# Will this change to a Trainium2 kernel pass its check?

The kernel runs 3 model parts in a row (ast, sdxl, stablelm) on the 8 cores of one Trainium2 chip. It is written with Tile and Bass and kept as a source tree under src/, which a build step joins into one file. The check builds it, runs it in the instruction-level simulator with the race detector on, and compares the outputs with a reference. The source before the change passes.

## The change

~~~diff
--- a/src/common/attend.py
+++ b/src/common/attend.py
@@ -66,6 +66,7 @@
                 self.row(0, 0)
             else:
                 rest.step(name)
+        scores(2)
         self.block(0, 0, 0)
         self.row(0, 1)
         self.block(0, 0, 1)
@@ -78,9 +79,8 @@
         scores(2)
         self.block(0, 2, 0)
         meanwhile()
-        scores(2)
         self.block(0, 2, 1)
-        meanwhile()
+        scores(2)
         self.row(1)
         scores(2)
         for u in range(1, last):
@@ -278,7 +278,7 @@
             ins = nc.tensor.transpose(out[:, tb * P : (tb + 1) * P], mixn.ap[:, tb, :], k.ident[:])
         m = k.pe.tick(ins)
         mixn.give(k.pe)
-        self.place(u, m, out, slice(0, UNIT), self.turn_bank, u >= self.last - 2)
+        self.place(u, m, out, slice(0, UNIT), self.turn_bank, u >= self.last - 1)
         self.after_unit(u)
     def block_turn(self, blocks, bank, done):
         k, nc, u = self.k, self.k.nc, self.last
--- a/src/common/qkv.py
+++ b/src/common/qkv.py
@@ -21,7 +21,8 @@
             own(k, p, s, banks)
             spread(k, p, slots[0], [(tally, mark) for _, tally, mark in p.h_ready])
             continue
-        k.warm(s.warm, k.arena.banks[7])
+        if got != "die_b":
+            k.warm(s.warm, k.arena.banks[5])
         tally, mark = p.got[got]
         tally.wait(T, mark)
         spread(k, p, slots[0], [(tally, mark)])
@@ -62,9 +63,9 @@
     if slot == 0:
         ready = [*ready, k.exchange.left("sum")]
     for tally, mark in ready:
-        tally.wait(k.nc.vector, mark)
-    k.dve.tick(k.nc.vector.tensor_copy(p.h_flat[:, :, slot * OWN : (slot + 1) * OWN], p.hTq[:, slot]))
-    p.flat_mark = k.dve.at
+        tally.wait(k.nc.gpsimd, mark)
+    k.pool.tick(k.nc.gpsimd.tensor_copy(p.h_flat[:, :, slot * OWN : (slot + 1) * OWN], p.hTq[:, slot]))
+    p.flat_mark = k.pool.at
 def block(k, p, s, b, slots, bank):
     w = k.stream.use(f"{s.layer}_kq")
     a, z = slots[0], slots[-1] + 1
@@ -114,7 +115,7 @@
         units, bank, w = s.heads.units, k.arena.banks[s.v_banks[n]], k.stream.use(f"{s.layer}_v")
         out, middle = bank.ap[:, : units * HEAD], s.chunks // 2
         if half == 0:
-            k.dve.wait(nc.tensor, p.flat_mark)
+            k.pool.wait(nc.tensor, p.flat_mark)
             bank.claim(nc.tensor)
         for c in range(middle * half, s.chunks if half else middle):
             h = p.h_flat[:, c, n * P : (n + 1) * P]
--- a/src/sdxl/self_attention.py
+++ b/src/sdxl/self_attention.py
@@ -18,8 +18,8 @@
     share(k, p, norm, y0, lambda: k.warm(11, k.arena.banks[1]), buffer=p.hTq)
     p.ones = zero_row(k, p.Q)
     k.warm(1, k.arena.banks[5])
-    k.stream.window(13, k.exchange.left("die_b"))
     kqv(k, p, Split("sdxl", HEADS, CHUNKS, BANKS, START, LATER))
+    k.stream.window(13, k.exchange.left("k"))
 def out(k, p, y0):
     nc, ex = k.nc, k.exchange
     bias, banks = p.wide_of("b_o"), k.arena.banks[0:4]
~~~

## Review

The diff moves the flat copy in qkv.py to the gpsimd engine, changes warm banks, moves the stream window and reorders attend.py. What do the first 80 lines of src/common/qkv.py show of who writes p.h_flat and what p.flat_mark covers?

~~~text
$ cat -n src/common/qkv.py | sed -n '1,80p'
1	from src.common.dims import ACTF, ALU, DIE, HEAD, OWN, P, UNIT
2	from src.common.heads import far_plan
3	GROUPS = (((0,), None), ((1,), "pair_a"), ((2,), "die_a"), ((3,), "die_b"))
4	V_CHUNKS = 3
5	class Split:
6	    def __init__(self, layer, heads, chunks, banks, start, later=(), q_on_act=False, bias=None, warm=0):
7	        self.layer, self.heads, self.chunks, self.bias, self.warm, units = layer, heads, chunks, bias, warm, heads.units
8	        self.kq_banks, self.v_banks, self.half_banks = banks
9	        self.start, self.later, self.q_on_act = start, later, q_on_act
10	        self.contents = [("k", u) for u in range(units)] + [("q", u) for u in range(units)]
11	        self.k_blocks = (units + 1) // 2
12	def kqv(k, p, s, hooks={}):
13	    units, ex, T, pool = s.heads.units, k.exchange, k.nc.tensor, k.nc.gpsimd
14	    p.q_marks = {}
15	    p.got.pop("v", None)
16	    banks = [k.arena.banks[i] for i in s.kq_banks]
17	    for slots, got in GROUPS:
18	        if got in hooks:
19	            hooks[got]()
20	        if not got:
21	            own(k, p, s, banks)
22	            spread(k, p, slots[0], [(tally, mark) for _, tally, mark in p.h_ready])
23	            continue
24	        k.warm(s.warm, k.arena.banks[7])
25	        tally, mark = p.got[got]
26	        tally.wait(T, mark)
27	        spread(k, p, slots[0], [(tally, mark)])
28	        last = slots is GROUPS[-1][0]
29	        if last:
30	            for eng in (k.nc.vector, k.nc.scalar):
31	                for sent in map(ex.sent, ("k0", "k")):
32	                    sent.wait(eng, sent.at)
33	        for b in range(s.k_blocks):
34	            mark = block(k, p, s, b, slots, banks[b])
35	            if not last:
36	                continue
37	            evacuate(k, p, s, b, banks[b], mark)
38	            if b == 0:
39	                if "past" in p.got:
40	                    tally, mark = p.got["past"]
41	                    tally.wait(pool, mark)
42	                send(k, p, "k0", far_plan(slice(0, 1), K=p.K), (k.dve,))
43	    p.k_marks = [(k.dve, k.dve.at), (k.act, k.act.at)]
44	    send(k, p, "k", far_plan(slice(1, units), K=p.K))
45	    p.rest = Rest(k, p, s, banks)
46	def send(k, p, name, plan, tallies=None):
47	    for tally in tallies or (k.dve, k.act):
48	        tally.wait(k.nc.gpsimd, tally.at)
49	    k.exchange.send(name, plan, distances=(DIE,))
50	    p.got[name] = k.exchange.got(name)
51	def own(k, p, s, banks):
52	    T, last = k.nc.tensor, len(p.h_ready) - 1
53	    for n, (c, tally, mark) in enumerate(p.h_ready):
54	        tally.wait(T, mark)
55	        w = k.stream.use_chunk(f"{s.layer}_kq", c)
56	        for b, bank in enumerate(banks):
57	            if n == 0:
58	                bank.claim(T)
59	            ins = T.matmul(bank.ap[:, :OWN], lhsT=w[:, b * P : (b + 1) * P], rhs=p.hTq[:, 0, c, :], start=n == 0, stop=n == last)
60	    k.pe.tick(ins)
61	def spread(k, p, slot, ready):
62	    if slot == 0:
63	        ready = [*ready, k.exchange.left("sum")]
64	    for tally, mark in ready:
65	        tally.wait(k.nc.vector, mark)
66	    k.dve.tick(k.nc.vector.tensor_copy(p.h_flat[:, :, slot * OWN : (slot + 1) * OWN], p.hTq[:, slot]))
67	    p.flat_mark = k.dve.at
68	def block(k, p, s, b, slots, bank):
69	    w = k.stream.use(f"{s.layer}_kq")
70	    a, z = slots[0], slots[-1] + 1
71	    out = bank.ap[:, a * OWN : z * OWN].rearrange("p (s t) -> p s t", t=OWN)
72	    for c in range(s.chunks):
73	        ins = k.nc.tensor.matmul(out, lhsT=w[:, c, b * P : (b + 1) * P], rhs=p.hTq[:, a:z, c, :], start=c == 0, stop=c == s.chunks - 1)
74	    return k.pe.tick(ins)
75	def evacuate(k, p, s, b, bank, mark, engines=None):
76	    nc = k.nc
77	    for side, (eng, tally) in enumerate(engines or ((nc.vector, k.dve), (nc.scalar, k.act))):
78	        name, u = s.contents[2 * b + side]
79	        rows = slice(side * HEAD, (side + 1) * HEAD)
80	        k.pe.wait(eng, mark)
~~~

Lines 61-67 show spread copying p.hTq into p.h_flat on vector, with p.flat_mark as its last mark; the readers were not in these lines. What do lines 80 to 150 show of the readers of p.h_flat and of the Rest class that attend.py steps?

~~~text
$ cat -n src/common/qkv.py | sed -n '80,155p'
80	        k.pe.wait(eng, mark)
81	        dst = p.K[0:HEAD, 0, u, :] if name == "k" else p.Q[0:HEAD, u * UNIT : (u + 1) * UNIT]
82	        src, bias = bank.ap[rows, :UNIT], s.bias(b)[rows] if s.bias else None
83	        if eng is nc.vector:
84	            tally.tick(nc.vector.tensor_copy(dst, src) if bias is None else nc.vector.tensor_scalar(dst, src, bias, None, ALU.add))
85	        else:
86	            tally.tick(nc.scalar.copy(dst, src) if bias is None else nc.scalar.activation(dst, src, ACTF.Identity, bias=bias))
87	        if name == "q":
88	            p.q_marks[u] = tally, tally.at
89	        bank.give(tally)
90	class Rest:
91	    def __init__(self, k, p, s, banks):
92	        self.k, self.p, self.s = k, p, s
93	        self.blocks = list(zip(range(s.k_blocks, s.heads.units), banks[s.k_blocks :]))
94	        self.halves = [(n, half) for n in range(V_CHUNKS) for half in range(2)]
95	        self.v_left = k.exchange.left("v")
96	        self.on_sent = None
97	    def step(self, name):
98	        if name == "q":
99	            self.queries()
100	        else:
101	            self.values()
102	        if not (self.blocks or self.halves):
103	            self.p.h_pair_read = (self.k.pe, self.k.pe.at)
104	    def queries(self):
105	        k, s = self.k, self.s
106	        b, bank = self.blocks.pop(0)
107	        mark = block(k, self.p, s, b, range(1, DIE), bank)
108	        evacuate(k, self.p, s, b, bank, mark, 2 * ((k.nc.scalar, k.act) if s.q_on_act else (k.nc.vector, k.dve),))
109	        if not self.blocks:
110	            k.stream.release(f"{s.layer}_kq", mark)
111	    def values(self):
112	        k, p, s, nc = self.k, self.p, self.s, self.k.nc
113	        n, half = self.halves.pop(0)
114	        units, bank, w = s.heads.units, k.arena.banks[s.v_banks[n]], k.stream.use(f"{s.layer}_v")
115	        out, middle = bank.ap[:, : units * HEAD], s.chunks // 2
116	        if half == 0:
117	            k.dve.wait(nc.tensor, p.flat_mark)
118	            bank.claim(nc.tensor)
119	        for c in range(middle * half, s.chunks if half else middle):
120	            h = p.h_flat[:, c, n * P : (n + 1) * P]
121	            ins = nc.tensor.matmul(out, lhsT=h, rhs=w[:, c, :], start=c == 0, stop=c == s.chunks - 1)
122	        if half == 0:
123	            return
124	        k.pe.wait(nc.scalar, k.pe.tick(ins))
125	        self.v_left[0].wait(nc.scalar, self.v_left[1])
126	        k.act.tick(nc.scalar.copy(p.V[:, 0, n, 0:units, 0:HEAD], out.rearrange("p (u e) -> p u e", u=units)))
127	        bank.give(k.act)
128	        k.act.wait(nc.gpsimd, k.act.at)
129	        k.exchange.send("v", far_plan(slice(0, units), V=p.V, chunk=n), distances=(DIE,))
130	        if not self.halves:
131	            k.stream.release(f"{s.layer}_v")
132	            p.v_marks = [(k.act, k.act.at)]
133	            p.got["v"] = k.exchange.got("v")
134	            self.on_sent()
~~~

Line 117 waits with the dve tally on p.flat_mark and line 120 reads h_flat on the PE; the give in line 89 releases banks by tally. What does attend.py show of the order of scores, blocks, rest steps and turn_bank?

~~~text
$ cat -n src/common/attend.py | sed -n '1,80p'
1	from src.common.dims import ACTF, ALU, AXIS, BF16, DIE, HEAD, P, SCALE, UNIT
2	from src.common.heads import mix_plan
3	from src.common.tally import Slot
4	def attend(k, p, heads, windows, after_v=None, gelu=True, v_bias=None):
5	    ex, nc = k.exchange, k.nc
6	    att = Attention(k, heads, p)
7	    k.stream.ahead = 3
8	    def v_sent():
9	        k.stream.window(windows[0], ex.left("v"))
10	        if after_v:
11	            after_v()
12	    def after_unit(u):
13	        ex.drain("k0", "k", "v")
14	        for tally in (k.act, k.dve):
15	            tally.wait(nc.gpsimd, tally.at)
16	        last = u == heads.units - 1
17	        ex.send(heads.arrival(u), mix_plan(heads, u, p.mixT, p.mix_in), distances=range(DIE))
18	        if u == 0:
19	            k.stream.window(windows[1], (k.pe, k.pe.at + 8))
20	        if last:
21	            n = ex.sent("past").at // 8
22	            ex.send("past", lambda me, to: [(k.ident[:32, 0:1], k.token[:, n : n + 1])], distances=(DIE,))
23	            p.got["past"] = ex.got("past")
24	    ready = [(k.pool, p.ones), *p.k_marks]
25	    for eng in (nc.scalar, nc.vector):
26	        for name in heads.arrivals():
27	            ex.sent(name).wait(eng, ex.sent(name).at)
28	    p.rest.on_sent = v_sent
29	    att.run(ready, p, after_unit, v_bias)
30	    for name in heads.arrivals():
31	        p.got[name] = ex.got(name)
32	    if gelu:
33	        nc.scalar.preload_act_table(ACTF.Gelu_apprx_tanh)
34	class Attention:
35	    def __init__(self, k, heads, p):
36	        self.k, self.h = k, heads
37	        self.Q, self.K, self.V, self.mixT, self.PT, self.mixn = p.Q, p.K, p.V, p.mixT, p.PT, p.mixn
38	        b = k.arena.banks
39	        self.s_banks, self.t_banks, self.a_bank, self.r_bank = b[0:4], b[4:6], b[6], b[7]
40	        self.turn_bank = Slot(self.r_bank.ap[:HEAD])
41	        self.turn_bank.credits = list(self.r_bank.credits)
42	        self.nm2, self.nmb, self.recs = p.maxima
43	        self.maxima, self.rows, self.row_read, self.t_marks, self.norm_marks = {}, {}, {}, {}, {}
44	        self.scored = self.exps = 0
45	    def run(self, ready, p, after_unit, v_bias):
46	        self.p, self.far_k, self.after_unit, self.v_bias = p, (p.got["k0"], p.got["k"]), after_unit, v_bias
47	        self.q_marks, rest = p.q_marks, p.rest
48	        last = self.last = self.h.units - 1
49	        steps = [(u, tb, half) for u in range(1, last + 1) for tb in range(3) for half in range(2)]
50	        later = list(rest.s.later)
51	        def meanwhile():
52	            if later:
53	                for name in later.pop(0):
54	                    rest.step(name)
55	        def scores(n=1):
56	            for step in steps[:n]:
57	                self.score(*step)
58	            del steps[:n]
59	        for name in rest.s.start:
60	            if name in ("own", "far"):
61	                for tally, mark in ready:
62	                    tally.wait(self.k.nc.tensor, mark)
63	                for tb in range(3):
64	                    self.half(tb, int(name == "far"))
65	            elif name == "row":
66	                self.row(0, 0)
67	            else:
68	                rest.step(name)
69	        self.block(0, 0, 0)
70	        self.row(0, 1)
71	        self.block(0, 0, 1)
72	        meanwhile()
73	        scores(2)
74	        self.block(0, 1, 0)
75	        self.row(0, 2)
76	        self.block(0, 1, 1)
77	        meanwhile()
78	        scores(2)
79	        self.block(0, 2, 0)
80	        meanwhile()
~~~

The diff changes the second part of attend.py in lines 81-83 and 281: what do lines 80 to 159 show of the calls of row, block and meanwhile?

~~~text
$ cat -n src/common/attend.py | sed -n '80,159p'
80	        meanwhile()
81	        scores(2)
82	        self.block(0, 2, 1)
83	        meanwhile()
84	        self.row(1)
85	        scores(2)
86	        for u in range(1, last):
87	            first = u == 1
88	            self.chunk(u, 0)
89	            scores()
90	            self.before_last(u - 1)
91	            self.chunk(u, 1)
92	            if not first:
93	                self.finish(u - 1)
94	            scores()
95	            self.chunk(u, 2)
96	            if first:
97	                self.block_values(0, 0, self.a_bank)
98	            scores()
99	            self.chunk(u, 3)
100	            if first:
101	                self.block_values(0, 1, self.a_bank)
102	            scores()
103	            self.chunk(u, 4)
104	            if first:
105	                self.finish(0)
106	            scores()
107	            if not first:
108	                self.values(u, 0)
109	                self.values(u, 1)
110	            self.row(u + 1)
111	            self.chunk(u, 5)
112	            if first:
113	                self.values(u, 0)
114	                self.values(u, 1)
115	            self.values(u, 2)
116	            self.turn(u - 1)
117	            self.values(u, 3)
118	            scores()
119	        self.block(last, 0, 0)
120	        self.before_last(last - 1)
121	        self.block(last, 0, 1)
122	        self.finish(last - 1)
123	        self.block(last, 1, 0)
124	        self.block_values(last, 0, self.s_banks[0])
125	        self.block(last, 1, 1)
126	        self.turn(last - 1)
127	        self.block(last, 2, 0)
128	        self.block_values(last, 1, self.s_banks[1])
129	        self.block(last, 2, 1)
130	        self.block_values(last, 2, self.s_banks[2])
131	        self.block_turn((0, 1), self.turn_bank, False)
132	        self.block_turn((2,), self.s_banks[3], True)
133	        self.r_bank.credits += self.turn_bank.credits
134	    def query(self, u, tb):
135	        tally, mark = self.q_marks[u]
136	        tally.wait(self.k.nc.tensor, mark)
137	        return self.Q[:, u * UNIT + tb * P : u * UNIT + (tb + 1) * P]
138	    def half(self, tb, half):
139	        k, nc = self.k, self.k.nc
140	        bank = k.arena.banks[self.p.rest.s.half_banks[tb]]
141	        if half == 1:
142	            self.far_k[0][0].wait(nc.tensor, self.far_k[0][1])
143	        q = self.query(0, tb)
144	        bank.claim(nc.tensor)
145	        k.pe.wait(nc.vector, k.pe.tick(nc.tensor.matmul(bank.ap[:, :UNIT], lhsT=q, rhs=self.K[:, half, 0, :], start=True, stop=True)))
146	        k.dve.tick(nc.vector.tensor_reduce(self.nm2[:, 0, tb, half : half + 1], bank.ap[:, :UNIT], axis=AXIS.X, op=ALU.max, negate=True))
147	        bank.give(k.dve)
148	        if half == 1:
149	            k.dve.wait(nc.vector, k.dve.at)
150	            nm = self.nm2[:, 0, tb]
151	            self.maxima[0, tb] = k.dve.tick(nc.vector.tensor_tensor(self.nmb[:, 0, tb : tb + 1], nm[:, 0:1], nm[:, 1:2], op=ALU.min))
152	    def score(self, u, tb, half):
153	        k, nc = self.k, self.k.nc
154	        self.scored += half == 0
155	        first = 2 * ((self.scored + 1) % 2)
156	        pair, q = self.s_banks[first : first + 2], self.query(u, tb)
157	        pair[half].claim(nc.tensor)
158	        if half == 1:
159	            self.far_k[1][0].wait(nc.tensor, self.far_k[1][1])
~~~

Lines 45-85 show four meanwhile calls and four scores(2) calls before the loop of line 86; the change leaves three and five. What do lines 159 to 235 show of score, row, block and chunk, and of the pairs of banks behind them?

~~~text
$ cat -n src/common/attend.py | sed -n '159,236p'
159	            self.far_k[1][0].wait(nc.tensor, self.far_k[1][1])
160	        ins = nc.tensor.matmul(pair[half].ap[:, :UNIT], lhsT=q, rhs=self.K[:, half, u, :], start=True, stop=True)
161	        if half == 0:
162	            return
163	        k.pe.wait(nc.vector, k.pe.tick(ins))
164	        if u >= 2:
165	            k.pe.wait(nc.vector, self.row_read[u - 2])
166	        src = k.arena.psum[:, first : first + 2, :UNIT]
167	        self.maxima[u, tb] = k.dve.tick(nc.vector.tensor_reduce(self.nmb[:, u % 2, tb : tb + 1], src, axis=AXIS.XY, op=ALU.max, negate=True))
168	        for bank in pair:
169	            bank.give(k.dve)
170	    def row(self, u, block=None):
171	        k, nc = self.k, self.k.nc
172	        blocks = range(3) if block is None else (block,)
173	        k.dve.wait(nc.tensor, self.maxima[u, blocks[-1]])
174	        self.r_bank.claim(nc.tensor)
175	        out = self.r_bank.ap[HEAD : HEAD + 1]
176	        for tb in blocks:
177	            ins = nc.tensor.matmul(out[:, tb * P : (tb + 1) * P], lhsT=self.nmb[:, u % 2, tb : tb + 1], rhs=k.ident[:], start=True, stop=True)
178	        self.row_read[u] = k.pe.tick(ins)
179	        k.pe.wait(nc.scalar, k.pe.at)
180	        a, z = blocks[0] * P, (blocks[-1] + 1) * P
181	        m = k.act.tick(nc.scalar.copy(self.Q[HEAD : HEAD + 1, u * UNIT + a : u * UNIT + z], out[:, a:z]))
182	        for tb in blocks:
183	            self.rows[u, tb] = m
184	        self.r_bank.give(k.act)
185	    def keys(self, u, c):
186	        half, c = divmod(c, 3)
187	        return self.K[:, half, u, c * P : (c + 1) * P]
188	    def exp_bank(self):
189	        self.exps += 1
190	        bank = self.t_banks[self.exps % 2]
191	        bank.claim(self.k.nc.tensor)
192	        return bank
193	    def exp(self, step, ins, bank, src, dst):
194	        k, nc, u = self.k, self.k.nc, step[0]
195	        k.pe.wait(nc.scalar, k.pe.tick(ins))
196	        self.PT[u % 2].claim(nc.scalar)
197	        self.t_marks[step] = k.act.tick(nc.scalar.activation(dst, src, ACTF.Exp, scale=SCALE))
198	        bank.give(k.act)
199	    def chunk(self, u, c):
200	        k, nc = self.k, self.k.nc
201	        k.act.wait(nc.tensor, self.rows[u, 2])
202	        bank = self.exp_bank()
203	        ins = nc.tensor.matmul(bank.ap[:, :UNIT], lhsT=self.keys(u, c), rhs=self.Q[:, u * UNIT : (u + 1) * UNIT], start=True, stop=True)
204	        self.exp((u, c), ins, bank, bank.ap[:, :UNIT], self.PT[u % 2].ap[:, c, :])
205	    def block(self, u, tb, half):
206	        k, nc = self.k, self.k.nc
207	        k.act.wait(nc.tensor, self.rows[u, tb])
208	        bank, q = self.exp_bank(), self.query(u, tb)
209	        for c in range(3):
210	            ins = nc.tensor.matmul(bank.ap[:, c * P : (c + 1) * P], lhsT=self.keys(u, 3 * half + c), rhs=q, start=True, stop=True)
211	        src = bank.ap[:, :UNIT].rearrange("p (c n) -> p c n", c=3)
212	        self.exp((u, tb, half), ins, bank, src, self.PT[u % 2].ap[:, 3 * half : 3 * half + 3, tb * P : (tb + 1) * P])
213	    def wait_values(self, far):
214	        for tally, mark in self.p.v_marks:
215	            tally.wait(self.k.nc.tensor, mark)
216	        if far:
217	            tally, mark = self.p.got["v"]
218	            tally.wait(self.k.nc.tensor, mark)
219	    def sum(self, u, tb, c, out, start, stop):
220	        lhsT, v = self.PT[u % 2].ap[:, c, tb * P : (tb + 1) * P], self.V[:, c // 3, c % 3, u, : HEAD + 1]
221	        return self.k.nc.tensor.matmul(out, lhsT=lhsT, rhs=v, start=start, stop=stop, skip_group_check=True)
222	    def values(self, u, c):
223	        k, n = self.k, HEAD + 1
224	        if c == 0:
225	            self.a_bank.claim(k.nc.tensor)
226	        k.act.wait(k.nc.tensor, self.t_marks[u, c])
227	        for tb in range(3):
228	            ins = self.sum(u, tb, c, self.a_bank.ap[:, tb * n : (tb + 1) * n], (c, tb) == (0, 0), c == 5)
229	        if c == 5:
230	            self.summed(u, ins)
231	    def block_values(self, u, tb, bank):
232	        k, n = self.k, HEAD + 1
233	        col = tb * n if u == 0 else 0
234	        if u or tb == 0:
235	            bank.claim(k.nc.tensor)
236	        for half in range(2):
~~~

The remaining part of attend.py holds the place call that the change alters. What do lines 236 to 315 show of place, turn, block_turn and before_last, and of what the last argument of place selects?

~~~text
$ cat -n src/common/attend.py | sed -n '236,315p'
236	        for half in range(2):
237	            self.wait_values(half == 1)
238	            k.act.wait(k.nc.tensor, self.t_marks[u, tb, half])
239	            for c in range(3 * half, 3 * half + 3):
240	                ins = self.sum(u, tb, c, bank.ap[:, col : col + n], c == 0, c == 5)
241	        if u == 0 and tb == 2:
242	            self.summed(u, ins)
243	        elif u:
244	            m = k.pe.tick(ins)
245	            if tb == 2:
246	                self.PT[u % 2].give(k.pe)
247	            self.divide(u, m, bank, slice(tb, tb + 1))
248	    def summed(self, u, ins):
249	        m = self.k.pe.tick(ins)
250	        self.PT[u % 2].give(self.k.pe)
251	        self.divide(u, m, self.a_bank, slice(0, 3))
252	    def before_last(self, u):
253	        if u:
254	            self.values(u, 4)
255	    def finish(self, u):
256	        if u:
257	            self.values(u, 5)
258	        else:
259	            self.block_values(0, 2, self.a_bank)
260	    def divide(self, u, mark, bank, blocks):
261	        k, nc, count = self.k, self.k.nc, blocks.stop - blocks.start
262	        k.pe.wait(nc.vector, mark)
263	        sums = bank.ap[:, : count * (HEAD + 1)].rearrange("t (b n) -> t b n", b=count)
264	        rec = self.recs[:, u % 2, blocks]
265	        k.dve.wait(nc.vector, k.dve.tick(nc.vector.reciprocal(rec, sums[:, :, HEAD])))
266	        mixn = self.mixn[u % 2]
267	        mixn.claim(nc.vector)
268	        wide = rec.unsqueeze(2).to_broadcast([P, count, HEAD])
269	        k.dve.tick(nc.vector.tensor_tensor(mixn.ap[:, blocks], sums[:, :, :HEAD], wide, op=ALU.mult))
270	        bank.give(k.dve)
271	        self.norm_marks[u] = k.dve.at
272	    def turn(self, u):
273	        k, nc = self.k, self.k.nc
274	        k.dve.wait(nc.tensor, self.norm_marks[u])
275	        self.turn_bank.claim(nc.tensor)
276	        out, mixn = self.turn_bank.ap.bitcast(BF16), self.mixn[u % 2]
277	        for tb in range(3):
278	            ins = nc.tensor.transpose(out[:, tb * P : (tb + 1) * P], mixn.ap[:, tb, :], k.ident[:])
279	        m = k.pe.tick(ins)
280	        mixn.give(k.pe)
281	        self.place(u, m, out, slice(0, UNIT), self.turn_bank, u >= self.last - 2)
282	        self.after_unit(u)
283	    def block_turn(self, blocks, bank, done):
284	        k, nc, u = self.k, self.k.nc, self.last
285	        k.dve.wait(nc.tensor, self.norm_marks[u])
286	        bank.claim(nc.tensor)
287	        out, mixn = bank.ap.bitcast(BF16)[:HEAD], self.mixn[u % 2]
288	        for tb in blocks:
289	            ins = nc.tensor.transpose(out[:, tb * P : (tb + 1) * P], mixn.ap[:, tb, :], k.ident[:])
290	        m = k.pe.tick(ins)
291	        self.place(u, m, out, slice(blocks[0] * P, (blocks[-1] + 1) * P), bank, done)
292	        if done:
293	            mixn.give(k.pe)
294	            self.after_unit(u)
295	    def place(self, u, mark, src, span, bank, on_dve):
296	        k, nc = self.k, self.k.nc
297	        at, src = self.h.mix_col(u), src[:, span]
298	        dst = self.mixT[self.h.mix_rows(u), at + span.start : at + span.stop]
299	        bias = self.v_bias(u) if self.v_bias else None
300	        eng, tally = (nc.vector, k.dve) if on_dve else (nc.scalar, k.act)
301	        k.pe.wait(eng, mark)
302	        if on_dve:
303	            tally.tick(nc.vector.tensor_copy(dst, src) if bias is None else nc.vector.tensor_scalar(dst, src, bias, None, ALU.add))
304	        else:
305	            tally.tick(nc.scalar.copy(dst, src) if bias is None else nc.scalar.activation(dst, src, ACTF.Identity, bias=bias))
306	        bank.give(tally)
~~~

The count of entries in later decides whether the removed meanwhile drops work. Where in src/ are START, LATER, BANKS, Split and heads.units set?

~~~text
$ grep -rnE 'LATER|START|BANKS|Split\(|kqv\(|Heads\(|HEADS' src
src/sdxl/self_attention.py:5:from src.sdxl.config import BANKS, CHUNKS, EPS, HEADS, LATER, PIECES, START, Y0_BANKS
src/sdxl/self_attention.py:13:        Y0_BANKS,
src/sdxl/self_attention.py:22:    kqv(k, p, Split("sdxl", HEADS, CHUNKS, BANKS, START, LATER))
src/sdxl/self_attention.py:37:    project(k, p, "sdxl_o", p.mix_in, PIECES, banks, seeds, HEADS.phases(p.got))
src/sdxl/config.py:8:NORM_BANKS = ((0, 3, False), (3, 5, True), (5, 8, False), (8, 10, True))
src/sdxl/config.py:9:Y0_BANKS = ((0, 2, False), (2, 3, True), (3, 4, False), (4, 6, True))
src/sdxl/config.py:11:HEADS = Heads(5)
src/sdxl/config.py:12:BANKS = ((0, 1, 2, 3, 6), (5, 4, 3), (0, 1, 2))
src/sdxl/config.py:13:START, LATER = ("v", "v", "own", "q", "far", "v", "row", "v"), (("v",), ("v",), ("q",))
src/sdxl/layer.py:4:from src.sdxl.config import HEADS
src/sdxl/layer.py:11:    attend(k, p, HEADS, windows=(13, 13), after_v=lambda: (gather(), memory.send(k, p)), gelu=False)
src/sdxl/mlp.py:5:from src.sdxl.config import CHUNKS, EPS, HEADS, NORM_BANKS, OWN_BLOCKS, PIECES
src/sdxl/mlp.py:15:        NORM_BANKS,
src/sdxl/mlp.py:17:        lands_on=("k0", "k", "v", *HEADS.arrivals(), "memory", "past"),
src/sdxl/plan.py:7:from src.sdxl.config import CHUNKS, HEADS, MEM, MEM_CHUNKS, OWN_BLOCKS, OWN_KV, WIDTH
src/sdxl/plan.py:18:    out += [Entry(f"sdxl_o{i}", CHUNKS, HeadRows(k.ins["sdxl_w_o"], HEADS, 640 * i, 640)) for i in range(2)]
src/sdxl/cross_attention.py:5:from src.sdxl.config import CHUNKS, EPS, HEADS, MEM, NORM_BANKS, PIECES
src/sdxl/cross_attention.py:11:    ready = layer_norm(k, p.x, EPS, NORM_BANKS, g, b, filler=lambda: k.warm(9, k.arena.banks[5]))
src/sdxl/cross_attention.py:120:    for name in HEADS.arrivals():
src/common/qkv.py:12:def kqv(k, p, s, hooks={}):
src/ast/config.py:9:NORM_BANKS = ((0, 2, False), (2, 3, True), (3, 5, False), (5, 6, True))
src/ast/config.py:11:HEADS = Heads(3)
src/ast/config.py:12:BANKS = ((0, 1, 2), (4, 5, 6), (0, 1, 3))
src/ast/config.py:13:START = ("v", "v", "q", "own", "v", "v", "v", "far", "v", "row")
src/ast/layer.py:2:from src.ast.config import HEADS, LAYERS, OWN_BLOCKS, WIDTH
src/ast/layer.py:11:    clear_qk(k, p.Q, p.K, p.V, slice(0, HEADS.units))
src/ast/layer.py:17:        ones_row(k, p.K, slice(0, HEADS.units))
src/ast/layer.py:20:        rest = slice(HEADS.units, 5)
src/ast/layer.py:33:        attend(k, p, HEADS, windows=(22, 0), v_bias=v_bias)
src/ast/mlp.py:1:from src.ast.config import CHUNKS, DOWN, EPS, NORM_BANKS, OWN_BLOCKS, PIECES, UP
src/ast/mlp.py:10:    norm = Norm(EPS, lambda c: cols.get(("g_m", i), c), lambda c: cols.get(("b_m", i), c), NORM_BANKS, GROUPS)
src/ast/plan.py:1:from src.ast.config import CHUNKS, DOWN, HEADS, LAYERS, OWN_BLOCKS, UP, WIDTH
src/ast/plan.py:12:OWN_HEADS = HEADS.units * HEAD
src/ast/plan.py:53:        out.append(Entry(f"ast{i}_o", CHUNKS, HeadRows(of("o"), HEADS)))
src/ast/attention.py:1:from src.ast.config import BANKS, CHUNKS, EPS, HEADS, NORM_BANKS, PIECES, START
src/ast/attention.py:10:    share(k, p, Norm(EPS, g, b, NORM_BANKS, GROUPS, grouped=GROUP), x, filler, buffer=p.hTq)
src/ast/attention.py:13:    kqv(k, p, Split(f"ast{i}", HEADS, CHUNKS, BANKS, START, q_on_act=True, bias=lambda b: cols.by_layer("b_kq", i, b), warm=1), hooks)
src/ast/attention.py:24:    project(k, p, f"ast{i}_o", p.mix_in, PIECES, banks, seeds, HEADS.phases(p.got), meanwhile)
src/stablelm/config.py:9:HEADS = 8
src/stablelm/config.py:10:PAIRS = HEADS // 2
(53 lines in all)
~~~

config.py line 13 gives LATER three entries, so three meanwhile calls suffice. Line 12 puts the third values chunk in bank 3, and after the first added scores(2) the next pair by line 155 is banks 2 and 3, between the two v halves of that chunk. What do claim and give in tally.py do with such a bank?

~~~text
$ cat -n src/common/tally.py | sed -n '1,80p'
1	class Tally:
2	    def __init__(self, tc, name):
3	        self.sem = tc.alloc_semaphore(name)
4	        self.at = 0
5	        self.seen = {}
6	    def tick(self, ins, by=1):
7	        ins.then_inc(self.sem, by)
8	        self.at += by
9	        return self.at
10	    def expect(self, by):
11	        self.at += by
12	        return self.at
13	    def wait(self, eng, mark):
14	        if mark > self.seen.get(eng.engine, 0):
15	            eng.wait_ge(self.sem, mark)
16	            self.seen[eng.engine] = mark
17	class Slot:
18	    def __init__(self, ap):
19	        self.ap = ap
20	        self.credits = []
21	    def claim(self, eng):
22	        for tally, mark in self.credits:
23	            tally.wait(eng, mark)
24	        self.credits = []
25	    def give(self, tally, mark=None):
26	        self.credits.append((tally, tally.at if mark is None else mark))
~~~

Slot.claim empties its credits, and with no give of bank 3 between them a second claim waits for nothing, so a score claim of bank 3 between the two v halves is not held. In ast, last is 2, so unit 0 moves from vector to scalar in place with a v_bias. Where in src/ are v_bias, by_layer and the cols loads and turns, which ACT must have waited for?

~~~text
$ grep -rnE 'v_bias|by_layer|cols\.(turn|load)|def turn|wide_of' src
src/sdxl/self_attention.py:25:    bias, banks = p.wide_of("b_o"), k.arena.banks[0:4]
src/sdxl/mlp.py:25:        wide=("sdxl_b_down", p.wide_of("b_down")),
src/sdxl/plan.py:59:    def wide_of(self, key):
src/sdxl/plan.py:72:            k.side(f"sdxl_{key}", self.wide_of(key), k.ins[f"sdxl_{key}"][:].partition_broadcast(OWN))
src/sdxl/memory.py:17:def turn(k, p):
src/sdxl/cross_attention.py:101:def turn(k, p, g, mark):
src/sdxl/cross_attention.py:142:    bias, banks = p.wide_of("b_co"), k.arena.banks[0:4]
src/schedule.py:35:        a.cols.load(nc.sync)
src/schedule.py:44:            s.cols.load(nc.sync)
src/schedule.py:45:            q.cols.load(nc.sync)
src/schedule.py:47:        stages = [lambda: s.cols.turn(k.arena.banks[6]), *lm_plan.constants(k, q, *k.arena.banks[6:8])]
src/common/consts.py:37:    def turn(self, bank):
src/common/consts.py:49:    def by_layer(self, key, layer, n):
src/common/attend.py:4:def attend(k, p, heads, windows, after_v=None, gelu=True, v_bias=None):
src/common/attend.py:29:    att.run(ready, p, after_unit, v_bias)
src/common/attend.py:45:    def run(self, ready, p, after_unit, v_bias):
src/common/attend.py:46:        self.p, self.far_k, self.after_unit, self.v_bias = p, (p.got["k0"], p.got["k"]), after_unit, v_bias
src/common/attend.py:272:    def turn(self, u):
src/common/attend.py:299:        bias = self.v_bias(u) if self.v_bias else None
src/ast/layer.py:26:            qkv(k, p, i, x, lambda: (warm(5), p.early.turn(k.arena.banks[0])), dict(pair_a=first_steps, die_a=lambda: p.cols.turn(k.arena.banks[7])))
src/ast/layer.py:32:        v_bias = lambda u, i=i: p.cols.by_layer("b_v", i, u)[:HEAD]
src/ast/layer.py:33:        attend(k, p, HEADS, windows=(22, 0), v_bias=v_bias)
src/ast/mlp.py:17:        wide=(f"b_down{i}", p.wide_of("b_down", i)),
src/ast/plan.py:23:    def turn(self, bank):
src/ast/plan.py:81:    def wide_of(self, key, layer, cols=WIDTH):
src/ast/plan.py:86:            k.side(f"{key}{i}", self.wide_of(key, i, src.shape[0]), src.partition_broadcast(OWN))
src/ast/attention.py:13:    kqv(k, p, Split(f"ast{i}", HEADS, CHUNKS, BANKS, START, q_on_act=True, bias=lambda b: cols.by_layer("b_kq", i, b), warm=1), hooks)
src/ast/attention.py:19:    bias, banks = p.wide_of("b_o", i), k.arena.banks[4:6]
src/stablelm/plan.py:69:        p.cols.turn(bank_b)
src/stablelm/plan.py:82:    def turn(i):
src/stablelm/attention.py:82:def turn(k, p, b):
src/stablelm/heads.py:76:def turn_values(k, p, mark):
~~~

The v_bias is p.cols.by_layer of b_v, and evacuate takes its ast bias from by_layer too, through s.bias. What do consts.py lines 25 to 60 show of who writes cols and which engines wait?

~~~text
$ cat -n src/common/consts.py | sed -n '1,65p'
1	from src.common.dims import ALU, BF16, F32, HEAD, P, UNIT
2	def identity(k):
3	    nc, ident = k.nc, k.ident
4	    m = k.pool.tick(nc.gpsimd.memset(ident[:], 1.0))
5	    k.pool.wait(nc.gpsimd, m)
6	    k.pool.tick(
7	        nc.gpsimd.affine_select(
8	            out=ident[:], in_=ident[:], pattern=[[1, P]], compare_op=ALU.is_equal, fill=0.0, base=0, channel_multiplier=-1
9	        )
10	    )
11	    k.ident_mark = k.pool.at
12	class Columns:
13	    def __init__(self, k, name, offset, parts, rows_at):
14	        self.k, self.name, self.parts, self.first = k, f"{name}_cols", parts, {}
15	        total, self.layer_cols = 0, {}
16	        for key, src in parts:
17	            n = max(row + s.shape[0] for row, _, s in src) if isinstance(src, list) else src.shape[-1] // P
18	            self.first[key] = total
19	            self.layer_cols[key] = n // 2
20	            total += n
21	        assert total <= P
22	        self.total = total
23	        self.rows = k.arena.put(f"{name}_rows", [P, P], BF16, rows_at)
24	        self.cols = k.arena.put(f"{name}_cols", [P, total], F32, offset)
25	    def load(self, queue, keys=None):
26	        for key, src in self.parts:
27	            at = self.first[key]
28	            if keys is not None and key not in keys:
29	                continue
30	            if isinstance(src, list):
31	                for row, col, s in src:
32	                    n, m = s.shape
33	                    self.k.side(self.name, self.rows[at + row : at + row + n, col : col + m], s, queue)
34	            else:
35	                n = src.shape[-1] // P
36	                self.k.side(self.name, self.rows[at : at + n, :], src.rearrange("(n p) -> n p", p=P), queue)
37	    def turn(self, bank):
38	        k, nc = self.k, self.k.nc
39	        k.loaded(self.name, nc.tensor)
40	        k.pool.wait(nc.tensor, k.ident_mark)
41	        bank.claim(nc.tensor)
42	        out = bank.ap.bitcast(BF16)[:, : self.total]
43	        m = k.pe.tick(nc.tensor.transpose(out, self.rows[: self.total, :], k.ident[: self.total, : self.total]))
44	        k.pe.wait(nc.vector, m)
45	        m = k.dve.tick(nc.vector.tensor_copy(self.cols[:], out))
46	        bank.give(k.dve)
47	        for eng in (nc.vector, nc.scalar):
48	            k.dve.wait(eng, m)
49	    def by_layer(self, key, layer, n):
50	        at = self.first[key] + 2 * n + layer
51	        return self.cols[:, at : at + 1]
52	    def get(self, key, start=0, n=1):
53	        key, layer = key if key not in self.first else (key, 0)
54	        at = self.first[key] + layer * self.layer_cols[key] + start
55	        return self.cols[:, at : at + n]
56	def clear_qk(k, Q, K, V, units):
57	    nc = k.nc
58	    k.dve.tick(nc.vector.memset(V[:, 0, :, units, HEAD:], 1.0))
59	    k.dve.tick(nc.vector.memset(Q[64:P, units.start * UNIT : units.stop * UNIT], 0.0))
60	    k.dve.tick(nc.vector.memset(K[64:P, :, units], 0.0))
61	def ones_row(k, K, units):
62	    k.dve.wait(k.nc.vector, k.dve.at)
63	    k.dve.tick(k.nc.vector.memset(K[64:65, :, units], 1.0))
64	def zero_row(k, Q):
65	    nc = k.nc
~~~

consts.py lines 44-48 show scalar waiting for cols, which covers the bias of place on scalar. attend.py shows no PE wait on the DVE maximum of the new bank 3 pair before the second v half (lines 73-77). Which lines in docs/ name a race detector or race condition, with its rule for ordering?

~~~text
$ grep -rnE 'race detector|race condition|[Dd]etects? races|racy|detect_race|ordered by semaphores|unordered access' docs/trainium-docs
(library or docs, not printed)
~~~

The last grep pointed to docs/trainium-docs/memories/02-psum.md line 206 for the rule of the race detector on banks. What do lines 180 to 210 say of two engines on one bank?

~~~text
$ cat -n docs/trainium-docs/memories/02-psum.md | sed -n '180,212p'
(library or docs, not printed)
~~~

02-psum.md line 206 says that the detector reports unordered accesses of two engines to one bank and partition quadrant. The score pair falls on bank 3 inside the open values group of the sdxl part. Does the check report this as a data race?

## Verdict

1. sdxl/config.py lines 12-13: the third values chunk uses bank 3; its first half is in the first meanwhile (attend.py line 72), its second in the next (line 77).
2. Before, line 73 was the first scores call and took banks 0 and 1 (lines 154-156). The added scores(2) before line 69 takes these, so line 73 now takes banks 2 and 3, inside the open group.
3. tally.py lines 21-24: the first half emptied the credits of bank 3, so the score claim waits for nothing; qkv.py lines 116-118 claim only for half 0, so the second half ignores what the DVE gave at attend.py line 169.
4. The DVE reads banks 2 and 3 (line 167). From there to line 77 the PE waits on ACT marks, query marks and the older maximum of row(0, 2) (line 173). The score's start also destroys the first half, so values would be wrong too.
5. LATER has three entries, so the removed meanwhile drops nothing; nmb reuse keeps row_read (line 165).
6. ACT waits for cols (consts.py lines 47-48), which covers place.
7. Line 117 of qkv.py now waits for the pool mark; send of k precedes the window, so no cycle was seen.
8. Open, weighed low: overwrite of h_flat bytes by the pool copy, and bank 5 in warm. The race weighs most.

Forecast: data race.

## The check

~~~text
tile_stack_ast_sdxl_stablelm.py: 37 modules, 2706 lines
E   concourse.bass_interp.WorkerRaceCondition: Worker process crashed during simulation: 3 (exit code 1), 4 (exit code 1), 5 (exit code 1), 6 (exit code 1)
E   Worker 3 raised bass_rust.RaceCondition: Serialization hazard (Pool instruction with Q7 core 0 writing SBUF partitions 64-79 then Pool instruction with Q7 core 4 writing SBUF partitions 64-79): the earlier instruction is Pool instruction #20 and engine Pool is only synchronized with Pool instructions through #19 when the current instruction issues; two Q7 cores both reading, or both writing, the same 16 SBUF partitions at the same time can corrupt data and hang the Pool engine (seen on trn2 hardware). Make the Pool engine wait for the earlier instruction's completion before it issues the current one.
E   Earlier instruction:
E   I-5744 :  PL Memset wait:S[pool_done]>=13 out=[dt.bfloat16@timed_kernel/Q_108_set+122880:[[1920, 1], [1, 1920]]] mode=Const constant=0  update:S[pool_done]++1 layer=timed_kernel
E   Current instruction:
E   I-5774 :  PL TensorCopy wait:S[sent_sum]>=16 out=[dt.bfloat16@timed_kernel/ast_h_flat_107_set:[[2304, 128], [384, 6], [1, 96]]] in=[dt.bfloat16@timed_kernel/ast_hT_106_set:[[2304, 128], [1, 576]]]  update:S[pool_done]++1 layer=timed_kernel
E   (The other workers' errors are in this exception's `raised`, and on stderr.)
1 failed
~~~

## Finding the cause

The verdict of data race holds, but the first message names another pair: the Pool memset of the Q row with pool_done and the TensorCopy of h_flat, which waits on sent_sum but not on pool_done. Which other Pool compute instructions stand in src/, and what do they wait for?

~~~text
$ grep -rnE 'k\.pool|gpsimd\.(memset|tensor|affine|iota|partition|select)|pool\.(wait|tick)' src
src/sdxl/memory.py:6:        k.pool.wait(nc.gpsimd, k.pool.at)
src/sdxl/memory.py:7:        k.pool.tick(emit())
src/sdxl/memory.py:8:    pool(lambda: nc.gpsimd.memset(p.Vc[:, :, HEAD], 1.0))
src/sdxl/memory.py:9:    pool(lambda: nc.gpsimd.memset(p.nmcT[:], 0.0))
src/sdxl/memory.py:10:    pool(lambda: nc.gpsimd.tensor_copy(p.onehot[:], k.ident[:, 0:4].unsqueeze(2).to_broadcast([P, 4, P])))
src/sdxl/memory.py:15:        k.pool.wait(nc.gpsimd, k.pool.at)
src/sdxl/memory.py:16:        k.pool.tick(nc.gpsimd.memset(p.q2[rows, :, side, :], 0.0))
src/sdxl/cross_attention.py:118:    k.pool.wait(nc.tensor, k.pool.at)
src/common/norm.py:14:        k.pool.tick(k.nc.gpsimd.memset(self.small[:, 7:8], -0.5))
src/common/norm.py:30:    k.pool.wait(nc.gpsimd, k.pool.at)
src/common/norm.py:31:    k.pool.wait(V, k.pool.tick(nc.gpsimd.tensor_tensor(rs, rs, b.small[:, 7:8], op=ALU.pow)))
src/common/section.py:15:        for tally in (k.pe, k.act, k.dve, k.pool):
src/common/consts.py:4:    m = k.pool.tick(nc.gpsimd.memset(ident[:], 1.0))
src/common/consts.py:5:    k.pool.wait(nc.gpsimd, m)
src/common/consts.py:6:    k.pool.tick(
src/common/consts.py:7:        nc.gpsimd.affine_select(
src/common/consts.py:11:    k.ident_mark = k.pool.at
src/common/consts.py:40:        k.pool.wait(nc.tensor, k.ident_mark)
src/common/consts.py:67:    k.pool.wait(nc.gpsimd, k.pool.at)
src/common/consts.py:68:    return k.pool.tick(nc.gpsimd.memset(Q[64:65], 0.0))
src/common/attend.py:24:    ready = [(k.pool, p.ones), *p.k_marks]
src/common/qkv.py:67:    k.pool.tick(k.nc.gpsimd.tensor_copy(p.h_flat[:, :, slot * OWN : (slot + 1) * OWN], p.hTq[:, slot]))
src/common/qkv.py:68:    p.flat_mark = k.pool.at
src/common/qkv.py:118:            k.pool.wait(nc.tensor, p.flat_mark)
src/ast/plan.py:26:        k.pool.wait(nc.tensor, k.ident_mark)
src/stablelm/layer.py:14:        pool(lambda: nc.gpsimd.memset(t[HEAD:P], 0.0))
src/stablelm/layer.py:16:        pool(lambda: nc.gpsimd.memset(t[HEAD : HEAD + 1], 1.0))
src/stablelm/layer.py:17:    pool(lambda: nc.gpsimd.memset(p.Q[PART : PART + 1], 1.0))
src/stablelm/layer.py:18:    pool(lambda: nc.gpsimd.memset(p.V[:], 1.0))
src/stablelm/layer.py:19:    pool(lambda: nc.gpsimd.memset(p.V_far[PART:P], 0.0))
src/stablelm/layer.py:20:    k.pool.wait(nc.gpsimd, k.pool.at)
src/stablelm/layer.py:24:                nc.gpsimd.wait_ge(k.pool.sem, k.pool.at + n)
src/stablelm/layer.py:25:                nc.gpsimd.memset(t, value).then_inc(k.pool.sem, 1)
src/stablelm/layer.py:27:            nc.gpsimd.sem_inc(k.pool.sem, 3)
src/stablelm/layer.py:28:    k.pool.expect(3)
src/stablelm/layer.py:41:    nc.gpsimd.sem_inc(k.pool.sem, 1)
src/stablelm/layer.py:42:    drained = k.pool.expect(1)
src/stablelm/layer.py:46:        k.pool.wait(eng, drained)
src/stablelm/layer.py:58:        k.pool.tick(k.nc.gpsimd.memset(pt.ap[PART:P], 0.0))
src/stablelm/plan.py:75:        pool(lambda: nc.gpsimd.memset(p.masks[:], 0.0))
(44 lines in all)
~~~

The change has a second suspect, the score pair on bank 3. What do the lines of check.log that name an error show for the other workers, 4, 5 and 6?

~~~text
$ grep -rnE 'RaceCondition|Race|PsumBank|Current instruction|Earlier instruction|hazard' check.log
30:bass_rust.RaceCondition: Serialization hazard (Pool instruction with Q7 core 0 writing SBUF partitions 64-79 then Pool instruction with Q7 core 4 writing SBUF partitions 64-79): the earlier instruction is Pool instruction #20 and engine Pool is only synchronized with Pool instructions through #19 when the current in
48:bass_rust.RaceCondition: Serialization hazard (Pool instruction with Q7 core 0 writing SBUF partitions 64-79 then Pool instruction with Q7 core 4 writing SBUF partitions 64-79): the earlier instruction is Pool instruction #20 and engine Pool is only synchronized with Pool instructions through #19 when the current in
66:bass_rust.RaceCondition: Serialization hazard (Pool instruction with Q7 core 0 writing SBUF partitions 64-79 then Pool instruction with Q7 core 4 writing SBUF partitions 64-79): the earlier instruction is Pool instruction #20 and engine Pool is only synchronized with Pool instructions through #19 when the current in
84:bass_rust.RaceCondition: Serialization hazard (Pool instruction with Q7 core 0 writing SBUF partitions 64-79 then Pool instruction with Q7 core 4 writing SBUF partitions 64-79): the earlier instruction is Pool instruction #20 and engine Pool is only synchronized with Pool instructions through #19 when the current in
102:E   concourse.bass_interp.WorkerRaceCondition: Worker process crashed during simulation: 3 (exit code 1), 4 (exit code 1), 5 (exit code 1), 6 (exit code 1)
103:E   Worker 3 raised bass_rust.RaceCondition: Serialization hazard (Pool instruction with Q7 core 0 writing SBUF partitions 64-79 then Pool instruction with Q7 core 4 writing SBUF partitions 64-79): the earlier instruction is Pool instruction #20 and engine Pool is only synchronized with Pool instructions through #1
104:E   Earlier instruction:
106:E   Current instruction:
~~~

The Pool memset of the pair is in zero_row. What do lines 64 to 72 of consts.py show of the wait and the tick around this memset?

~~~text
$ cat -n src/common/consts.py | sed -n '60,80p'
60	    k.dve.tick(nc.vector.memset(K[64:P, :, units], 0.0))
61	def ones_row(k, K, units):
62	    k.dve.wait(k.nc.vector, k.dve.at)
63	    k.dve.tick(k.nc.vector.memset(K[64:65, :, units], 1.0))
64	def zero_row(k, Q):
65	    nc = k.nc
66	    k.pe.wait(nc.gpsimd, k.pe.at)
67	    k.pool.wait(nc.gpsimd, k.pool.at)
68	    return k.pool.tick(nc.gpsimd.memset(Q[64:65], 0.0))
~~~

The log shows the same Pool pair in the other workers, and lines 67-68 of consts.py show the memset waiting for the pool tally before it but nothing after. The open question is whether a wait of gpsimd on its own tally before each copy clears this message, and which message follows, with the bank 3 hazard still in the kernel.

The message names Pool instruction 20, the memset of Q[64:65] in zero_row (consts.py line 68, on Q7 core 0), and the TensorCopy into ast_h_flat from spread (qkv.py line 67, on Q7 core 4), both writing partitions 64-79. The diff moved spread from the vector engine to gpsimd. The copy of slot 0 waits for the marks of p.h_ready and for sent_sum (16), but not for pool_done, so Pool is synchronized through 19 only when it issues. On the vector engine no Pool instruction was involved, and the Pool computations in zero_row and in norm.py line 31 come after a wait on k.pool.at. The first attention of ast has no zero_row memset (p.ones is 0), so the printed pair likely arises in its second layer.

~~~diff
--- a/src/common/qkv.py
+++ b/src/common/qkv.py
@@ -64,6 +64,7 @@
         ready = [*ready, k.exchange.left("sum")]
     for tally, mark in ready:
         tally.wait(k.nc.gpsimd, mark)
+    k.pool.wait(k.nc.gpsimd, k.pool.at)
     k.pool.tick(k.nc.gpsimd.tensor_copy(p.h_flat[:, :, slot * OWN : (slot + 1) * OWN], p.hTq[:, slot]))
     p.flat_mark = k.pool.at
 def block(k, p, s, b, slots, bank):
~~~

The Pool hazard should be gone, since each copy waits for every earlier Pool tick. The run then likely reaches the sdxl attention and fails on bank 3, with a race between the vector maximum of a score pair and the matmul of the second values half.

~~~text
tile_stack_ast_sdxl_stablelm.py: 37 modules, 2707 lines
E   concourse.bass_interp.WorkerFailure: Worker process crashed during simulation: 1 (exit code 1), 3 (exit code 1), 4 (exit code 1), 5 (exit code 1), 6 (exit code 1), 7 (exit code 1), 8 (exit code 1)
E   Worker 1 raised RuntimeError: I-12354: start=True matmul into psum clears the has_written bits of its PSUM bank on partitions 0-127 while an accumulation group is still open there (no stop=True yet): that group's next start=False matmul would overwrite its partial sums instead of accumulating
E   caused by RuntimeError: in instruction I-12354: OpDebugInfo(OpDebugInfoData { op_name: None, tensorizer_id: None, filename: Some("tile_stack_ast_sdxl_stablelm.py"), lineno: Some(1461), bass_funcname: Some("common_attend__Attention.score"), kernel_name: Some("test_tile_stack_ast_sdxl_stablelm:timed_kernel"), 
E   (The other workers' errors are in this exception's `raised`, and on stderr.)
1 failed
~~~

The wait cleared the Pool message, and the run now stops in score with a start=True matmul on a bank with an open group, at the PSUM bank check and not at the race detector. Does beginning the pairs with banks 2 and 3 keep bank 3 free of scores while the third values chunk is open?

The message names a start=True matmul in Attention.score on a bank whose accumulation group is still open. In sdxl the third values chunk uses bank 3 (config.py line 12) and stays open from the first meanwhile to the second. The diff's added scores(2) before block(0, 0, 0) took banks 0 and 1, since line 155 of the old attend.py gave pair 0 to the first score, so the scores between the two meanwhile calls took banks 2 and 3. The claim could not hold them back: half 0 had emptied the credits (tally.py lines 21-24). Before the diff, the scores between these calls were the first pair, on banks 0 and 1, and the following ones came after half 1. Starting with banks 2 and 3 restores that placement.

~~~diff
--- a/src/common/attend.py
+++ b/src/common/attend.py
@@ -152,7 +152,7 @@
     def score(self, u, tb, half):
         k, nc = self.k, self.k.nc
         self.scored += half == 0
-        first = 2 * ((self.scored + 1) % 2)
+        first = 2 * (self.scored % 2)
         pair, q = self.s_banks[first : first + 2], self.query(u, tb)
         pair[half].claim(nc.tensor)
         if half == 1:
~~~

The open group message should disappear: the early pair uses banks 2 and 3 before the values claim of bank 3, the next uses 0 and 1, and the third follows half 1. The check likely passes; what stays less sure is the order of h_flat overwrites with the Pool copy.

~~~text
tile_stack_ast_sdxl_stablelm.py: 37 modules, 2707 lines
Relative error of output 0 in the simulator: 3.935e-03
Relative error of output 1 in the simulator: 4.765e-03
Relative error of output 2 in the simulator: 5.059e-03
1 passed
~~~

The fix was run again with one part left out at a time (lines of the changed kernel):
- src/common/attend.py:155: needed; without it: E   concourse.bass_interp.WorkerFailure: Worker process crashed during simulation: 2 (exit code 1)
- src/common/qkv.py:67: needed; without it: E   concourse.bass_interp.WorkerRaceCondition: Worker process crashed during simulation: 5 (exit code 1), 6 (exit code 1)

## Why

Two faults stood in the change. In src/common/qkv.py, spread issued the h_flat copy on gpsimd without waiting on pool_done for the memset of Q[64:65] in zero_row; the first run raised RaceCondition on this pair, and with the wait added the next run did not. In src/common/attend.py, the added scores(2) put the next pair on banks 2 and 3 while the third sdxl values chunk was open on bank 3; the second run stopped in score on an open group (its message names no bank), and swapping the pairs passed. Without either part the check failed again.

The verdict, data race, was right, but its trace rested on bank 3, where the second run raised a RuntimeError, and missed the Pool pair.

In both passing versions, scores between that chunk's halves used banks 0 and 1, and the h_flat copies ran on vector or waited for earlier Pool ticks.

Read before the verdict: src/common/qkv.py:1-80, src/common/qkv.py:80-155, src/common/attend.py:1-80, src/common/attend.py:80-159, src/common/attend.py:159-236, src/common/attend.py:236-315, src/common/tally.py:1-80, src/common/consts.py:1-65, docs/trainium-docs/memories/02-psum.md:180-212.
